# Will this change to a Trainium2 kernel pass its check?

The kernel runs 3 model parts in a row (stable3, qwenmoe, mobilellm) on the 8 cores of one Trainium2 chip. It is written with Tile and Bass and kept as a source tree under src/, which a build step joins into one file. The check builds it, runs it in the instruction-level simulator with the race detector on, and compares the outputs with a reference. The source before the change passes.

## The change

~~~diff
--- a/src/common/matmul.py
+++ /dev/null
@@ -1,6 +0,0 @@
-def accumulate(k, out, pairs, skip=False):
-    last = len(pairs) - 1
-    for i, (lhsT, rhs) in enumerate(pairs):
-        mm = k.nc.tensor.matmul(out, lhsT, rhs, start=i == 0, stop=i == last, skip_group_check=skip)
-    return mm
-
--- /dev/null
+++ b/src/common/pipeline.py
@@ -0,0 +1,28 @@
+def accumulate(k, out, pairs):
+    last = len(pairs) - 1
+    for i, (lhsT, rhs) in enumerate(pairs):
+        mm = k.nc.tensor.matmul(out, lhsT, rhs, start=i == 0, stop=i == last)
+    return mm
+def by_chunks(k, s, chunks, banks, spans, release=False):
+    ready = []
+    for c, (x, w) in enumerate(chunks):
+        last = c == len(chunks) - 1
+        for ps, at in zip(banks, spans):
+            mm = k.nc.tensor.matmul(ps[:], x, w[:, at], start=c == 0, stop=last)
+            if last:
+                ready.append(s.mark("pe", mm))
+        if release:
+            s.free(w, ready[-1] if last else s.mark("pe", mm))
+    return ready
+def copy_in_turn(k, s, banks, ready, outs, first=0):
+    for n, (ps, mark, out) in enumerate(zip(banks, ready, outs)):
+        lane = ("dve", "act")[(first + n) % 2]
+        s.wait(lane, mark)
+        s.mark(lane, k.evac(out, ps[:], lane))
+def through_banks(k, s, pieces):
+    read = {}
+    for bank, ps, pairs, view, out, lane in pieces:
+        s.wait("pe", *read.get(bank, ()))
+        s.wait(lane, s.mark("pe", accumulate(k, ps, pairs)))
+        read[bank] = (s.mark(lane, k.evac(out, view, lane)),)
+
--- a/src/mobilellm/mlp.py
+++ b/src/mobilellm/mlp.py
@@ -1,6 +1,6 @@
 from src.common import rows
 from src.common.gains import columns
-from src.common.matmul import accumulate
+from src.common.pipeline import accumulate
 from src.common.norms import inverse_root_by_steps
 from src.common.section import Section
 from src.common.types import ACT
--- a/src/mobilellm/qkv.py
+++ b/src/mobilellm/qkv.py
@@ -1,5 +1,5 @@
 from src.common.gains import columns
-from src.common.matmul import accumulate
+from src.common.pipeline import accumulate
 from src.common.norms import inverse_root
 from src.common.types import ACT, ALU
 from src.common.views import steps
--- a/src/qwenmoe/down.py
+++ b/src/qwenmoe/down.py
@@ -1,43 +1,30 @@
+from src.common.pipeline import by_chunks, copy_in_turn
 from src.common.section import Section
 from src.qwenmoe.config import BANK, CHUNKS, PARTS, PASS_ON, SPANS
-LAST = len(CHUNKS) - 1
-def rows(c):
-    return PARTS[CHUNKS[c][1]][1]
-def weights(k, name, c):
-    return k.stream["q_{}{}_{}".format(name, *CHUNKS[c])]
+def chunks(k, hidden, load):
+    hidT = k.buf(hidden)
+    return [(hidT[0 : PARTS[part][1], c, :], k.stream[f"q_{load}{x}_{part}"]) for c, (x, part) in enumerate(CHUNKS)]
 def first(k):
     with Section(k, "q_first") as s:
-        twice, part = k.buf("q_twice"), k.buf("q_part")
+        part = k.buf("q_part")
         banks = [k.bank(f"q_first_ps{n}") for n in range(PASS_ON // BANK)]
-        ready = []
-        for c in range(LAST + 1):
-            w = weights(k, "down", c)
-            for n, ps in enumerate(banks):
-                mm = k.nc.tensor.matmul(ps[:], twice[0 : rows(c), c, :], w[:, n * BANK : (n + 1) * BANK], start=c == 0, stop=c == LAST)
-                ready += [s.mark("pe", mm)] if c == LAST else []
-        for n, ps in enumerate(banks):
-            lane = ("dve", "act")[n % 2]
-            s.wait(lane, ready[n])
-            s.mark(lane, k.evac(part[:, n * BANK : (n + 1) * BANK], ps[:], lane))
+        spans = [slice(n * BANK, (n + 1) * BANK) for n in range(PASS_ON // BANK)]
+        ready = by_chunks(k, s, chunks(k, "q_twice", "down"), banks, spans)
+        copy_in_turn(k, s, banks, ready, [part[:, at] for at in spans])
 class Rest:
     def __init__(self, k, n):
-        self.k, self.n = k, n
-        self.name, self.at, self.to, self.width = SPANS[n]
-        self.lane, self.tile = ("dve", "act")[n % 2], None
+        self.k, self.n, self.tile = k, n, None
+        self.load, self.at, self.to, self.width = SPANS[n]
     def products(self, s):
-        k, hidT = self.k, self.k.buf("q_hidT")
-        self.tile = k.bank(f"q_rest_ps{self.n}")
-        for c in range(LAST + 1):
-            w = weights(k, self.name, c)[:, self.at : self.at + self.width]
-            mm = k.nc.tensor.matmul(self.tile[:], hidT[0 : rows(c), c, :], w, start=c == 0, stop=c == LAST)
-        return s.mark("pe", mm)
-    def out(self, s, *marks):
-        s.wait(self.lane, *marks)
-        s.mark(self.lane, self.k.evac(self.k.buf("q_rest")[:, self.to : self.to + self.width], self.k.touch(self.tile)[:], self.lane))
+        self.tile = self.k.bank(f"q_rest_ps{self.n}")
+        return by_chunks(self.k, s, chunks(self.k, "q_hidT", self.load), [self.tile], [slice(self.at, self.at + self.width)])
+    def out(self, s, ready):
+        out = self.k.buf("q_rest")[:, self.to : self.to + self.width]
+        copy_in_turn(self.k, s, [self.k.touch(self.tile)], ready, [out], first=self.n)
     def run(self):
         with Section(self.k, f"q_rest{self.n}") as s:
             self.out(s, self.products(s))
     def copy_out(self):
         with Section(self.k, f"q_rest{self.n}_out") as s:
-            self.out(s)
+            self.out(s, [("pe", 0)])
 
--- a/src/qwenmoe/hand_over.py
+++ b/src/qwenmoe/hand_over.py
@@ -1,3 +1,4 @@
+from src.common.pipeline import through_banks
 from src.common.section import Section
 from src.common.rows import columns
 from src.qwenmoe.config import OWN, PASS_ON, TOKENS, WIDTH
@@ -17,14 +18,12 @@
     exchange.send(k.buf("q_rest")[:], "R (S i) c -> S (R i) c")
 def rows(k):
     with Section(k, "q_rows", banks=(0, 1)) as s:
-        x1, recv, own, read = k.buf("s_own"), k.buf("q_recv2"), k.buf("q_own"), {}
+        x1, recv, own, pieces = k.buf("s_own"), k.buf("q_recv2"), k.buf("q_own"), []
         for n, (lo, hi, row) in enumerate(ROW_SPANS):
-            lane, ps = ("dve", "act")[n % 2], k.bank(f"q_row_ps{n}")[:, 0 : hi - lo]
-            first = row // UPPER * SPLIT
-            s.wait("pe", *read.get(n % 2, ()))
-            k.nc.tensor.matmul(ps, k.const.ident[row : row + OWN, row : row + OWN], x1[row : row + OWN, lo - first : hi - first], start=True, stop=False)
-            s.wait(lane, s.mark("pe", k.nc.tensor.matmul(ps, k.const.sums[0:TOKENS, :], recv[:, lo:hi], start=False, stop=True)))
-            read[n % 2] = (s.mark(lane, k.evac(own[:, lo:hi], ps, lane)),)
+            ps, on, first = k.bank(f"q_row_ps{n}")[:, 0 : hi - lo], slice(row, row + OWN), row // UPPER * SPLIT
+            pairs = [(k.const.ident[on, on], x1[on, lo - first : hi - first]), (k.const.sums[0:TOKENS, :], recv[:, lo:hi])]
+            pieces.append((n % 2, ps, pairs, ps, own[:, lo:hi], ("dve", "act")[n % 2]))
+        through_banks(k, s, pieces)
 def send_rows(k, exchange):
     y1 = k.buf("q_y1")
     exchange.send(k.buf("q_own")[:], lambda r: y1[r * OWN : (r + 1) * OWN, :])
--- a/src/stable3/down.py
+++ b/src/stable3/down.py
@@ -1,18 +1,12 @@
+from src.common.pipeline import by_chunks, copy_in_turn
 from src.common.section import Section
 from src.stable3.config import BANK, BANKS, CHUNKS
 def run(k):
     with Section(k, "s_down") as s:
         hidT, part = k.buf("s_hidT"), k.buf("s_part")
         banks = [k.bank(f"s_down_ps{n}") for n in range(BANKS)]
-        ready = []
-        for c, (_, rows) in enumerate(CHUNKS):
-            w, last = k.stream[f"s_down{c}"], c == len(CHUNKS) - 1
-            for n, ps in enumerate(banks):
-                mm = k.nc.tensor.matmul(ps[:], hidT[0:rows, c, :], w[:, n * BANK : (n + 1) * BANK], start=c == 0, stop=last)
-                ready += [s.mark("pe", mm)] if last or n == BANKS - 1 else []
-            s.free(w, ready[-1])
-        for n, ps in enumerate(banks):
-            lane = ("dve", "act")[n % 2]
-            s.wait(lane, ready[n - BANKS])
-            s.mark(lane, k.evac(part[:, n * BANK : (n + 1) * BANK], ps[:], lane))
+        spans = [slice(n * BANK, (n + 1) * BANK) for n in range(BANKS)]
+        chunks = [(hidT[0:rows, c, :], k.stream[f"s_down{c}"]) for c, (_, rows) in enumerate(CHUNKS)]
+        ready = by_chunks(k, s, chunks, banks, spans, release=True)
+        copy_in_turn(k, s, banks, ready, [part[:, at] for at in spans])
 
--- a/src/stable3/hand_over.py
+++ b/src/stable3/hand_over.py
@@ -1,3 +1,4 @@
+from src.common.pipeline import through_banks
 from src.common.section import Section
 from src.stable3.config import OWN, PIECES, SPLIT, TOKENS, UPPER
 def load(k):
@@ -8,16 +9,14 @@
     own, y0, width = k.buf("s_own"), k.buf("q_y0"), SPLIT // PIECES
     halves = [(0, "dve"), (UPPER, "act")]
     with Section(k, "s_spread", banks=(0, 1, 2, 3)) as s:
-        recv, read = k.buf("s_recv"), {}
+        recv, pieces = k.buf("s_recv"), []
         k.touch(own)
         for n in range(PIECES):
             for h, (row, lane) in enumerate(halves):
                 at, on, bank = n * width, slice(row, row + OWN), 2 * h + n % 2
-                ps = k.bank(f"s_row_ps{bank}")
-                s.wait("pe", *read.get(bank, ()))
-                columns = recv[0:108, h * SPLIT + at : h * SPLIT + at + width]
-                s.wait(lane, s.mark("pe", k.nc.tensor.matmul(ps[:], k.const.split[0:108, :], columns, start=True, stop=True)))
-                read[bank] = (s.mark(lane, k.evac(own[on, at : at + width], ps[on, :], lane)),)
+                ps, columns = k.bank(f"s_row_ps{bank}"), recv[0:108, h * SPLIT + at : h * SPLIT + at + width]
+                pieces.append((bank, ps[:], [(k.const.split[0:108, :], columns)], ps[on, :], own[on, at : at + width], lane))
+        through_banks(k, s, pieces)
     exchange.send_all([(y0[:, h * SPLIT : (h + 1) * SPLIT], own[row : row + OWN, :]) for h, (row, _) in enumerate(halves)], "R i c -> S (R i) c")
 def store(k):
     k.nc.gpsimd.dma_start(k.outs[0][:, :], k.buf("q_y0")[:])
~~~

## Review

The change moves matmul loops into a shared file and replaces the module src.common.matmul. Which files of src/ exist, and where could the tiles and sections be defined?

~~~text
$ wc -l src/*
    1 src/NAME
  206 src/build.py
   37 src/common/arena.py
   44 src/common/consts.py
   17 src/common/exchange.py
   27 src/common/gains.py
   30 src/common/kernel.py
    5 src/common/matmul.py
   28 src/common/norms.py
    3 src/common/rows.py
   39 src/common/section.py
    8 src/common/softmax.py
   29 src/common/stream.py
   19 src/common/to_first.py
    2 src/common/transpose.py
   32 src/common/turn.py
   11 src/common/types.py
    3 src/common/views.py
   27 src/main.py
   18 src/mobilellm/attention.py
   26 src/mobilellm/cache.py
   25 src/mobilellm/config.py
   20 src/mobilellm/enter.py
   29 src/mobilellm/finish.py
   49 src/mobilellm/mix.py
   69 src/mobilellm/mlp.py
   15 src/mobilellm/out_proj.py
   83 src/mobilellm/plan.py
   59 src/mobilellm/qkv.py
   21 src/mobilellm/scores.py
   16 src/mobilellm/tables.py
   14 src/qwenmoe/config.py
   42 src/qwenmoe/down.py
    9 src/qwenmoe/enter.py
   36 src/qwenmoe/gate_up.py
   33 src/qwenmoe/hand_over.py
   20 src/qwenmoe/norm.py
   49 src/qwenmoe/plan.py
  109 src/schedule.py
   13 src/stable3/config.py
   17 src/stable3/down.py
   30 src/stable3/gate_up.py
   23 src/stable3/hand_over.py
   23 src/stable3/norm.py
   33 src/stable3/plan.py
 1449 total
~~~

The list shows 45 files, with src/common/section.py and src/common/kernel.py as the likely home of Section, k.bank and k.evac. What do Section's mark, wait and free do, and how are marks counted?

~~~text
$ cat -n src/common/section.py | sed -n '1,39p'
1	from src.common.arena import BANK
2	from src.common.types import F32, LANES
3	class Section:
4	    def __init__(self, k, name, banks=()):
5	        self.k, self.name, self.numbers, self.banks = k, name, banks, {}
6	        self.counts, self.seen, self.done, self.freed = {}, {}, {}, set()
7	    def __enter__(self):
8	        self.k.touched, self.k.section = {}, self
9	        self.block = self.k.tc.tile_critical(name=self.name, done=self.done)
10	        self.block.__enter__()
11	        self.banks = {n: self.k.touch(self.k.psum.tile([128, 512], F32, name=f"{self.name}{n}", offset=n * BANK)) for n in self.numbers}
12	        return self
13	    def view(self, n, shape, dtype):
14	        view, size = self.banks[n][0 : shape[0], :], 1
15	        view = view.bitcast(dtype) if dtype != F32 else view
16	        for d in shape[1:]:
17	            size *= d
18	        names = "abcd"[: len(shape) - 1]
19	        return view[:, 0:size].rearrange(f"p ({' '.join(names)}) -> p {' '.join(names)}", **dict(zip(names, shape[1:])))
20	    def mark(self, lane, inst):
21	        inst.then_inc(self.k.lanes[lane], 1)
22	        self.counts[lane] = self.counts.get(lane, 0) + 1
23	        return lane, self.counts[lane]
24	    def wait(self, lane, *marks):
25	        for other, n in marks:
26	            if self.seen.get((lane, other), 0) < n:
27	                getattr(self.k.nc, LANES[lane]).wait_ge(self.k.lanes[other], n)
28	                self.seen[lane, other] = n
29	    def free(self, tile, *marks):
30	        self.freed.add(id(tile))
31	        for lane, n in marks:
32	            self.done.setdefault((self.k.lanes[lane], n), []).append(tile)
33	    def __exit__(self, *error):
34	        if not error[0]:
35	            for lane, n in self.counts.items():
36	                rest = [tile for tile in self.k.touched.values() if id(tile) not in self.freed]
37	                self.done.setdefault((self.k.lanes[lane], n), []).extend(rest)
38	        self.k.touched = self.k.section = None
39	        return self.block.__exit__(*error)
~~~

Section lines 20-32 show that mark counts one semaphore per lane within a section, that wait emits wait_ge when the seen count is below the mark, and that free records a tile under a lane count. What do k.bank, k.buf, k.touch and k.evac do when they are called?

~~~text
$ cat -n src/common/kernel.py | sed -n '1,30p'
1	import concourse.bass as bass
2	from src.common.arena import BANK
3	from src.common.types import LANES
4	class Kernel:
5	    def __init__(self, tc, ins, outs, arena):
6	        self.tc, self.nc, self.ins, self.outs, self.arena = tc, tc.nc, ins, outs, arena
7	        self.sbuf = self.psum = self.const = self.stream = self.pid = None
8	        self.tiles, self.turn = {}, 0
9	        self.touched = self.section = None
10	        self.lanes = {lane: tc.alloc_semaphore(f"lane_{lane}") for lane in LANES}
11	        self.ds = bass.ds
12	    def touch(self, tile):
13	        if self.touched is not None:
14	            self.touched[id(tile)] = tile
15	        return tile
16	    def buf(self, name):
17	        if name not in self.tiles:
18	            shape, dtype, _, _ = self.arena.want[name]
19	            self.tiles[name] = self.sbuf.tile(list(shape), dtype, name=name, offset=self.arena.at[name])
20	        return self.touch(self.tiles[name])
21	    def bank(self, name):
22	        shape, dtype, bank = self.arena.psum[name]
23	        if self.section and bank in self.section.banks:
24	            return self.section.view(bank, shape, dtype)
25	        return self.touch(self.psum.tile(list(shape), dtype, name=name, offset=bank * BANK))
26	    def evac(self, out, in_, engine=None):
27	        self.turn += 1
28	        if (engine or ("dve", "act")[self.turn % 2]) == "dve":
29	            return self.nc.vector.tensor_copy(out, in_)
30	        return self.nc.scalar.copy(out, in_)
~~~

Section lines 35-37 also show that tiles in k.touched that were not freed are released at the final count of each lane. Does the lookup k.stream[...] have effects, such as a load or a touch, that depend on when it is made?

~~~text
$ cat -n src/common/stream.py | sed -n '1,29p'
1	from src.common.arena import per_partition
2	IN_FLIGHT = 8
3	class Load:
4	    def __init__(self, name, shape, dtype, pieces):
5	        self.name, self.shape, self.dtype, self.pieces = name, shape, dtype, pieces
6	class Stream:
7	    def __init__(self, k, base, size):
8	        self.k, self.base, self.end, self.at = k, base, base + size, base
9	        self.tiles, self.count = {}, 0
10	        self.sems = [k.tc.alloc_semaphore(f"stream{i}") for i in range(IN_FLIGHT)]
11	    def place(self, size):
12	        size = -(-size // 32) * 32
13	        if self.at + size > self.end:
14	            self.at = self.base
15	        at, self.at = self.at, self.at + size
16	        return at
17	    def tile(self, one):
18	        at = self.place(per_partition(one.shape, one.dtype))
19	        return self.k.sbuf.tile(list(one.shape), one.dtype, name=one.name, offset=at)
20	    def load(self, loads):
21	        for one in loads:
22	            tile = self.tiles[one.name] = self.tile(one)
23	            sem = self.sems[self.count % IN_FLIGHT]
24	            self.count += 1
25	            with self.k.tc.tile_critical(name=f"load_{one.name}", done={(sem, 16 * len(one.pieces)): [tile]}):
26	                for view, src in one.pieces:
27	                    self.k.nc.sync.dma_start(view(tile), src).then_inc(sem, 16)
28	    def __getitem__(self, name):
29	        return self.k.touch(self.tiles[name])
~~~

Kernel lines 21-25 show bank returns a view when the section owns the bank and otherwise allocates a PSUM tile; stream line 29 only touches a stored tile. The change deletes src/common/matmul.py and drops the skip parameter of accumulate. Which lines of src/ import that module, call accumulate or mention skip?

~~~text
$ grep -rnE 'accumulate|common\.matmul|skip' src
src/qwenmoe/hand_over.py:12:        k.nc.tensor.matmul(ps[:, j, :], y0[:, columns(j, step)], k.const.pick_pair, start=j == 0, stop=False, skip_group_check=True)
src/qwenmoe/hand_over.py:14:        k.nc.tensor.matmul(ps[:, j, :], recv[:, columns(j, step)], k.const.sums[0:TOKENS, :], start=False, stop=True, skip_group_check=True)
src/mobilellm/mix.py:28:            nc.tensor.matmul(out, lhsT, rhs, start=u + pair == 0, stop=False, skip_group_check=True)
src/mobilellm/mix.py:34:        mm = nc.tensor.matmul(out, v[:, h, :, :].rearrange("b w e -> b (w e)"), new, start=False, stop=True, skip_group_check=True)
src/mobilellm/mlp.py:3:from src.common.matmul import accumulate
src/mobilellm/mlp.py:20:        done.append(s.mark("pe", accumulate(k, out, [(k.const.ident, half) for half in halves])))
src/mobilellm/mlp.py:44:            mm = accumulate(k, ps[name][:, c, :], [(w[:, j, rows.columns(c, STEP)], h[:, j, :]) for j in range(K)])
src/mobilellm/mlp.py:47:                total = s.mark("pe", accumulate(k, ss[:], [(k.const.ones[:], sq[:, j, :]) for j in range(K)]))
src/mobilellm/mlp.py:67:            mm = accumulate(k, ps[:, j - lo, :], [(w[:, c, rows.columns(j, STEP)], hidT[:, c, :]) for c in range(FC)])
src/mobilellm/finish.py:27:        mm = k.nc.tensor.matmul(ps[:, :, r], yT[:, i * STEP + r, :], k.const.ident, start=r == 0, stop=r == STEP - 1, skip_group_check=True)
src/mobilellm/out_proj.py:11:                mm = k.nc.tensor.matmul(ps[:, j, :], wo[0:n, c, columns(j, STEP)], mixT[0:n, c, :], start=j + c == 0, stop=last, skip_group_check=True)
src/mobilellm/qkv.py:2:from src.common.matmul import accumulate
src/mobilellm/qkv.py:22:        mm = accumulate(k, ps[:, c, :], [(w[:, j, at : at + 128], xg[:, j, :]) for j in range(K)])
src/mobilellm/qkv.py:25:            total = s.mark("pe", accumulate(k, ps_ss[:], [(k.const.ones[:], sq[:, j, :]) for j in range(K)]))
src/mobilellm/qkv.py:53:    v = s.mark("pe", accumulate(k, ps[:], [(xg[:, j, :], wv[:, j, :]) for j in range(K)]))
src/common/matmul.py:1:def accumulate(k, out, pairs, skip=False):
src/common/matmul.py:4:        mm = k.nc.tensor.matmul(out, lhsT, rhs, start=i == 0, stop=i == last, skip_group_check=skip)
~~~

The grep answered that accumulate is called in mobilellm/mlp.py and mobilellm/qkv.py without skip, and both files are redirected. Rest.products now returns a list instead of one mark: which lines of src/ use Rest, products, copy_out or out?

~~~text
$ grep -rnE 'Rest\b|products|copy_out|\.out\(|down\.|hand_over|rests?\b' src
src/qwenmoe/down.py:22:class Rest:
src/qwenmoe/down.py:27:    def products(self, s):
src/qwenmoe/down.py:36:        s.mark(self.lane, self.k.evac(self.k.buf("q_rest")[:, self.to : self.to + self.width], self.k.touch(self.tile)[:], self.lane))
src/qwenmoe/down.py:38:        with Section(self.k, f"q_rest{self.n}") as s:
src/qwenmoe/down.py:39:            self.out(s, self.products(s))
src/qwenmoe/down.py:40:    def copy_out(self):
src/qwenmoe/down.py:41:        with Section(self.k, f"q_rest{self.n}_out") as s:
src/qwenmoe/down.py:42:            self.out(s)
src/qwenmoe/hand_over.py:8:def hand_over(k, step):
src/qwenmoe/hand_over.py:17:    exchange.send(k.buf("q_rest")[:], "R (S i) c -> S (R i) c")
src/qwenmoe/plan.py:22:    a.add("q_rest", (TOKENS, WIDTH), BF16, "q_hand", "m_finish")
src/mobilellm/mlp.py:14:        down(k, s, products(k, s, h_done, sq_done))
src/mobilellm/mlp.py:36:def products(k, s, h_done, sq_done):
src/mobilellm/attention.py:10:        blocks = qkv.rotate(k, s, qkv.products(k, s, xg, sq))
src/mobilellm/qkv.py:16:def products(k, s, xg_done, sq_done):
src/schedule.py:12:import src.qwenmoe.hand_over as q_hand
src/schedule.py:17:import src.stable3.hand_over as s_hand
src/schedule.py:67:    s_down.run(k)
src/schedule.py:82:    q_down.first(k)
src/schedule.py:85:    return [q_down.Rest(k, n) for n in range(5)]
src/schedule.py:86:def mobilellm(k, rest):
src/schedule.py:89:    k.stream.load(m_plan.cache(k, "v") + m_plan.out(k))
src/schedule.py:90:    rest[0].run()
src/schedule.py:91:    rest[1].run()
src/schedule.py:92:    m_attention.run(k, q_hand.hand_over(k, m_config.STEP), rest[2].products)
src/schedule.py:97:    rest[2].copy_out()
src/schedule.py:98:    rest[3].run()
src/schedule.py:99:    rest[4].run()
src/common/section.py:36:                rest = [tile for tile in self.k.touched.values() if id(tile) not in self.freed]
src/common/section.py:37:                self.done.setdefault((self.k.lanes[lane], n), []).extend(rest)
~~~

Kernel line 23 decides between a view and a new PSUM tile by the bank number in the plan. On which banks do q_row_ps, q_rest_ps and q_first_ps lie in src/qwenmoe/plan.py?

~~~text
$ cat -n src/qwenmoe/plan.py | sed -n '1,49p'
1	from src.common import turn
2	from src.common.stream import Load
3	from src.common.types import BF16, F32
4	from src.qwenmoe.config import BANK, BLOCK, BLOCKS, CHUNKS, EXPERTS, K, LOADS, OWN, PARTS, PASS_ON, SPANS, STEP, TOKENS, WIDTH
5	def buffers(a):
6	    a.add("q_gates16", (TOKENS, EXPERTS), BF16, "start", "s_gate_up")
7	    a.add("q_gates", (128, EXPERTS, TOKENS), F32, "s_norm", "q_gate_up")
8	    a.add("q_y0", (TOKENS, 2560), BF16, "s_hand", "end")
9	    a.add("q_sq", (TOKENS, WIDTH), BF16, "q_norm", "q_gate_up")
10	    a.add("q_stat", (TOKENS, 4), F32, "q_norm", "q_gate_up")
11	    a.add("q_diagonal", (TOKENS, TOKENS), F32, "q_norm", "q_gate_up")
12	    a.add("q_r", (128, BLOCKS, TOKENS), F32, "q_norm", "q_gate_up")
13	    turn.buffers(a, "q_xT", K, TOKENS, "q_norm", "q_gate_up")
14	    for i in range(2):
15	        a.add(f"q_gate{i}", (128, len(PARTS), TOKENS), F32, "q_gate_up", "q_gate_up")
16	        a.add(f"q_sg{i}", (128, len(PARTS), TOKENS), F32, "q_gate_up", "q_gate_up")
17	        a.add(f"q_up{i}", (128, len(PARTS), TOKENS), F32, "q_gate_up", "q_gate_up")
18	    a.add("q_hidT", (128, len(CHUNKS), TOKENS), BF16, "q_gate_up", "m_mlp")
19	    a.add("q_twice", (128, len(CHUNKS), TOKENS), BF16, "q_gate_up", "q_down")
20	    a.add("q_part", (TOKENS, PASS_ON), BF16, "q_down", "q_hand")
21	    a.add("q_recv", (TOKENS, PASS_ON), BF16, "start", "q_hand")
22	    a.add("q_rest", (TOKENS, WIDTH), BF16, "q_hand", "m_finish")
23	    a.add("q_recv2", (TOKENS, WIDTH), BF16, "m_out", "m_finish")
24	    a.add("q_own", (OWN, WIDTH), BF16, "m_out", "end")
25	    a.add("q_y1", (TOKENS, WIDTH), BF16, "q_hand", "end")
26	    a.bank("q_r_ps", (128, TOKENS), F32, 4)
27	    a.bank("q_gates_ps", (128, EXPERTS, TOKENS), F32, 5)
28	    for i, name in enumerate(("gate", "up")):
29	        a.bank(f"q_{name}_ps", (128, len(PARTS), TOKENS), F32, i, 2 + i, i, 2 + i)
30	    a.bank("q_first_ps", (TOKENS, BANK), F32, 5, 6, 7)
31	    for n, (bank, span) in enumerate(zip((0, 1, 1, 0, 1), SPANS)):
32	        a.bank(f"q_rest_ps{n}", (TOKENS, span[3]), F32, bank)
33	    a.bank("q_sum_ps", (128, PASS_ON // 128, 12), F32, 0)
34	    a.bank("q_row_ps", (OWN, 512), F32, 0, 1, 0, 1, 0)
35	def gate_up(k, x):
36	    out, n = [], K // LOADS[x]
37	    for name, shared in (("gate", "w_sg"), ("up", "w_su")):
38	        w = k.ins[f"qwenmoe_w_{name}"][x, :, :] if x < EXPERTS else k.ins[f"qwenmoe_{shared}"][:, :]
39	        w = w.rearrange("(p r) f -> p r f", r=STEP)
40	        for s in range(LOADS[x]):
41	            out.append(Load(f"q_{name}{x}_{s}", (128, n, BLOCK), BF16, [(lambda t: t[:], w[:, s * n : (s + 1) * n, :])]))
42	    return out
43	def down(k, name, lo, hi):
44	    out = []
45	    for x, part in CHUNKS:
46	        first, n = PARTS[part]
47	        src = k.ins["qwenmoe_w_down"][x, :, lo:hi] if x < EXPERTS else k.ins["qwenmoe_w_sd"][:, lo:hi]
48	        out.append(Load(f"q_{name}{x}_{part}", (n, hi - lo), BF16, [(lambda t: t[:], src[first : first + n, :])]))
49	    return out
~~~

On which banks do s_row_ps and s_down_ps lie, and with what shapes, in src/stable3/plan.py?

~~~text
$ cat -n src/stable3/plan.py | sed -n '1,33p'
1	from src.common import turn
2	from src.common.stream import Load
3	from src.common.types import BF16, F32
4	from src.stable3.config import BANK, CHUNKS, HIDDEN, K, PIECES, SPLIT, STEP, TOKENS, WIDTH
5	def buffers(a):
6	    a.add("s_x", (TOKENS, WIDTH), BF16, "start", "s_norm")
7	    a.add("s_c", (TOKENS, WIDTH), BF16, "s_norm", "s_norm")
8	    a.add("s_stats", (TOKENS, 5, 6), F32, "s_norm", "s_norm")
9	    a.add("s_mean", (TOKENS, 2), F32, "s_norm", "s_norm")
10	    a.add("s_root", (TOKENS, 2), F32, "s_norm", "s_norm")
11	    turn.buffers(a, "s_hT", K, TOKENS, "s_norm", "s_gate_up")
12	    a.add("s_sg", (128, len(CHUNKS), TOKENS), F32, "s_gate_up", "s_gate_up")
13	    a.add("s_hidT", (128, len(CHUNKS), TOKENS), BF16, "s_gate_up", "s_down")
14	    a.add("s_part", (TOKENS, WIDTH), BF16, "s_down", "s_hand")
15	    a.add("s_recv", (128, WIDTH), BF16, "start", "s_hand")
16	    a.add("s_own", (128, SPLIT), BF16, "s_hand", "end")
17	    for i, name in enumerate(("gate", "up")):
18	        a.bank(f"s_{name}_ps", (128, 5, TOKENS), F32, 2 * i, 2 * i + 1)
19	    a.bank("s_down_ps", (TOKENS, BANK), F32, 3, 4, 5, 6, 7)
20	    a.bank("s_row_ps", (128, SPLIT // PIECES), F32, 0, 1, 2, 3)
21	def gate_up(k):
22	    out, step = [], 128 * STEP
23	    for s in range(K // STEP):
24	        for name in ("gate", "up"):
25	            src = k.ins[f"stable3_w_{name}"][s * step : (s + 1) * step, :].rearrange("(p r) f -> p r f", r=STEP)
26	            out.append(Load(f"s_{name}{s}", (128, STEP, HIDDEN), BF16, [(lambda t: t[:], src)]))
27	    return out
28	def down(k):
29	    out = []
30	    for c, (first, n) in enumerate(CHUNKS):
31	        src = k.ins["stable3_w_down"][first : first + n, :]
32	        out.append(Load(f"s_down{c}", (n, WIDTH), BF16, [(lambda t: t[:], src)]))
33	    return out
~~~

The by_chunks loop depends on CHUNKS having the shape the change unpacks. What are CHUNKS, BANKS, BANK, PIECES and SPLIT in src/stable3/config.py?

~~~text
$ cat -n src/stable3/config.py | sed -n '1,13p'
1	TOKENS = 96
2	WIDTH = 2560
3	HIDDEN = 864
4	K = WIDTH // 128
5	STEP = 5
6	CHUNKS = [(0, 128), (128, 128), (256, 128), (384, 128), (512, 112), (624, 112), (736, 128)]
7	PASS_ON = 2048
8	BANK = 512
9	BANKS = WIDTH // BANK
10	OWN = 12
11	SPLIT = WIDTH // 2
12	UPPER = 64
13	PIECES = 4
~~~

Schedule line 92 hands rest[2].products to m_attention.run, and the method now returns a list of marks rather than one mark, so its use there is open. How does src/mobilellm/attention.py use the value?

~~~text
$ cat -n src/mobilellm/attention.py | sed -n '1,18p'
1	import src.mobilellm.mix as mix
2	import src.mobilellm.out_proj as out_proj
3	import src.mobilellm.qkv as qkv
4	import src.mobilellm.scores as scores
5	from src.common.section import Section
6	from src.common.types import ACT
7	def run(k, ps_x, meanwhile):
8	    with Section(k, "m_attention", banks=(2, 3, 4, 5, 6, 7)) as s:
9	        xg, sq = qkv.norm(k, s, ps_x)
10	        blocks = qkv.rotate(k, s, qkv.products(k, s, xg, sq))
11	        v = qkv.values(k, s)
12	        p, pn = scores.run(k, s, blocks, meanwhile)
13	        pT, pnT = mix.transpose(k, s, p, pn)
14	        mixT = mix.run(k, s, pT, (pnT, v))
15	        out_proj.run(k, s, mixT)
16	    k.nc.scalar.preload_act_table(ACT.Silu)
17	def send(k, exchange):
18	    exchange.send(k.buf("m_z")[:], "R p k b -> S p R k b")
~~~

Attention line 12 passes the products method on as meanwhile to scores.run, so the use of its return value is still open. Does src/mobilellm/scores.py use the result as a mark?

~~~text
$ cat -n src/mobilellm/scores.py | sed -n '1,21p'
1	from src.common.softmax import softmax
2	from src.common.types import ALU
3	from src.mobilellm.config import HALF, HEADS, J, PAST, ROW, ROWS, SCALE, SPAN, UNITS
4	def run(k, s, blocks_done, meanwhile):
5	    nc, qb, kT = k.nc, k.buf("m_qb"), k.buf("m_kT")
6	    ps = k.bank("m_scores_ps")
7	    s.wait("pe", *blocks_done)
8	    for u in range(UNITS):
9	        mm = nc.tensor.matmul(ps[:], qb[:, u, :], kT[:, u, 0:SPAN], start=u == 0, stop=u == UNITS - 1)
10	    s.wait("dve", s.mark("pe", mm))
11	    meanwhile(s)
12	    e, p, pn, stat = k.buf("m_e")[0:ROWS, :], k.buf("m_p"), k.buf("m_pn"), k.buf("m_stat")[0:ROWS, :]
13	    e_done, r_done = softmax(k, s, e, ps[0:ROWS, :], stat, SCALE)
14	    s.wait("pool", e_done, r_done)
15	    pn_done = s.mark("pool", nc.gpsimd.tensor_scalar(pn[0:ROWS, :], k.const.new[0:ROWS, :], e[:, PAST:SPAN], stat[:, 0:1], ALU.mult, ALU.mult))
16	    s.wait("dve", r_done)
17	    for w in range(2):
18	        on = slice(w * ROW, w * ROW + HALF * HEADS)
19	        past = e[on, 0:PAST].rearrange("m (j s) -> m j s", j=J)
20	        p_done = s.mark("dve", nc.vector.tensor_scalar(p[on, :, w, :], past, stat[on, 0:1], None, ALU.mult))
21	    return p_done, pn_done
~~~

Scores line 11 discards the result of meanwhile, so the list from Rest.products reaches a wait in Rest.run alone among the printed callers. The change alters the order in which q_part, q_twice and the banks are first touched in q_first. Where does src/qwenmoe/gate_up.py create q_twice and q_hidT, so that they exist before q_first and the rest sections?

~~~text
$ cat -n src/qwenmoe/gate_up.py | sed -n '1,36p'
1	from src.common.section import Section
2	from src.common.turn import chunk
3	from src.common.types import ACT
4	from src.qwenmoe.norm import factors
5	from src.qwenmoe.config import EXPERTS, K, LOADS, PARTS, TOKENS
6	def run(k, x):
7	    nc, n = k.nc, len(PARTS)
8	    with Section(k, f"q_gate_up{x}") as s:
9	        sg, per_load = k.buf(f"q_sg{x % 2}"), K // LOADS[x]
10	        hidT, twice = (k.buf(name)[:, x * n : (x + 1) * n, :] for name in ("q_hidT", "q_twice"))
11	        ps, read = {}, {}
12	        for i, name in enumerate(("gate", "up")):
13	            ps[name] = k.bank(f"q_{name}_ps{x}")
14	            for j in range(K):
15	                w = k.stream[f"q_{name}{x}_{j // per_load}"]
16	                for c, (at, _) in enumerate(PARTS):
17	                    mm = nc.tensor.matmul(ps[name][:, c, :], w[:, j % per_load, at : at + 128], chunk(k, "q_xT", j, K), start=j + c == 0, stop=j + c == K + n - 2)
18	                if (j + 1) % per_load == 0:
19	                    read[name] = s.mark("pe", mm)
20	                    s.free(w, read[name])
21	        if x == 0:
22	            s.wait("dve", factors(k, s))
23	        gate, up, r = k.buf(f"q_gate{x % 2}"), k.buf(f"q_up{x % 2}"), k.buf("q_r")
24	        factor = [r[:, i : i + 1, :].to_broadcast([128, n, TOKENS]) for i in (EXPERTS, x)]
25	        s.wait("dve", read["gate"])
26	        s.wait("act", s.mark("dve", nc.vector.tensor_mul(gate[:], ps["gate"][:], factor[0])))
27	        silu = s.mark("act", nc.scalar.activation(sg[:], gate[:], ACT.Silu))
28	        s.wait("dve", read["up"])
29	        s.wait("dve", s.mark("dve", nc.vector.tensor_mul(up[:], ps["up"][:], factor[1])), silu)
30	        hid = s.mark("dve", nc.vector.tensor_mul(hidT, up[:], sg[:]))
31	        s.wait("pool", hid)
32	        for half in range(2):
33	            to = twice.rearrange("p c (g h i) -> p c g h i", g=4, h=2)[:, :, :, half, :]
34	            copied = s.mark("pool", nc.gpsimd.tensor_copy(to, hidT[:, :, 0:48].rearrange("p c (g i) -> p c g i", g=4)))
35	        s.free(k.buf("q_hidT"), hid, copied)
36	        s.free(k.buf("q_twice"), copied)
~~~

Gate_up line 10 creates q_hidT and q_twice before q_first, so the new touch order allocates neither later. Neither the effect of done's order nor the default of skip_group_check was shown; both stay open. Bank reuse, marks, releases and callers were worked through on printed lines and showed no difference. Does the changed kernel pass the check?

## Verdict

1. The change moves matmul, mark and copy loops into pipeline.py and makes views and stream lookups earlier. stream.py 28-29 only touches; kernel.py 23-24 returns views, since banks 0-1 (q plan 34) and 0-3 (s plan 20) belong to their sections.
2. Bank reuse: in the removed lines of both hand_over.py files the wait on read[bank] preceded the first matmul. through_banks keeps wait, matmuls, mark, lane wait, copy and piece order.
3. Weight release: s_down marked the last bank's matmul per chunk. by_chunks marks the same instruction, with 6 + 5 = 11 pe marks both ways (7 chunks, 5 banks: s config 6-9). ready[n-5] becomes the five final marks.
4. Rest.products returns a list; scores.py 11 discards it and Rest.run passes it to copy_in_turn. It adds one pe mark, as before, so m_attention counts stay.
5. copy_out's ("pe", 0) emits no wait_ge: section.py 26 tests 0 < 0. The old call emitted none either.
6. Build: grep shows accumulate imported in mlp.py and qkv.py, both redirected, without skip.
7. Open: q_first and products touch tiles in another order, and whether order in done matters was not shown; gate_up.py 10 already created q_twice and q_hidT. The default of skip_group_check was not shown either. This weighs most, but likely comes out harmless.

Forecast: passes.

## The check

~~~text
tile_stack_stable3_qwenmoe_mobilellm.py: 43 modules, 1288 lines
Relative error of output 0 in the simulator: 3.004e-03
Relative error of output 1 in the simulator: 4.413e-03
Relative error of output 2 in the simulator: 5.823e-03
1 passed
~~~

## What the pass rests on

The check passed, with relative errors of 3.004e-03, 4.413e-03 and 5.823e-03, so the pass was confirmed but not its reason. The patch leaves the pe wait in through_banks without marks. Does the race detector then report a matmul against the copy still reading its bank?

The wait of pe on read[bank] in through_banks keeps a matmul from overwriting a PSUM bank before the earlier copy out of it is done. In s_spread, eight pieces share four banks: the fifth (n=2, h=0) starts again on bank 0, which the dve copy of the first piece reads. In q_rows the third span returns to bank 0. The lane waits order each copy after its own matmul, not a later matmul after the copy. Without this wait nothing in the printed section lines orders the copy before the next matmul, so the kernel should fail as a data race, likely first in s_spread.

~~~diff
--- a/src/common/pipeline.py
+++ b/src/common/pipeline.py
@@ -22,7 +22,7 @@
 def through_banks(k, s, pieces):
     read = {}
     for bank, ps, pairs, view, out, lane in pieces:
-        s.wait("pe", *read.get(bank, ()))
+        s.wait("pe")
         s.wait(lane, s.mark("pe", accumulate(k, ps, pairs)))
         read[bank] = (s.mark(lane, k.evac(out, view, lane)),)
 
~~~

Data race: the build likely succeeds and the race detector reports RaceCondition between a PE matmul writing a PSUM bank of s_spread, likely bank 0, and the dve or act copy that reads the same bank.

~~~text
tile_stack_stable3_qwenmoe_mobilellm.py: 43 modules, 1288 lines
E   concourse.bass_interp.WorkerRaceCondition: Worker process crashed during simulation: 1 (exit code 1), 2 (exit code 1), 3 (exit code 1), 4 (exit code 1), 5 (exit code 1), 6 (exit code 1), 7 (exit code 1), 8 (exit code 1)
E   Worker 1 raised bass_rust.PsumBankConflict: PSUM bank conflict (core 0): PE WRITE(s_spread0_742) and the earlier DVE READ(s_spread0_742) both use PSUM bank 0, partitions 0-31, and nothing orders them: the earlier instruction is DVE instruction #29 and engine PE is only synchronized with DVE instructions through #28. Two engines may not access one 2048-byte PSUM bank within the same 32-partition quadrant at the same time, reads included and whether or not their bytes overlap (here partitions 0-11 on DVE and 0-127 on PE): the bank is one single-ported RAM per partition and the hardware does not arbitrate. On trn2 the NEFF runs to completion and NRT reports TRAINIUM_NC_ERROR_TYPE_PSUM_COLLISION (NRT_EXEC_COMPLETED_WITH_ERR, code 1004), a colliding read can return corrupted data and a colliding Activation or DVE write is mostly dropped; measured for every pairing of a PE write, an Activation read or write and a DVE read or write in one block, clean across quadrants and across banks. Order the two with a semaphore wait, or put them on different banks. (neuron-cc's scheduler fences suc
E   Prior Instruction I-748 : DVE TensorCopy wait:S[lane_dve]>=7 out=[dt.bfloat16@s_own_739_set:[[1280, 12], [1, 320]]] in=[dt.float32@s_spread0_742_set:[[512, 12], [1, 320]]]  update:S[lane_dve]++1 layer=timed_kernel
E   Current Instruction I-758 :  PE Matmult out=[dt.float32@s_spread0_742_set:[[512, 128], [1, 320]]] in=[dt.bfloat16@s_recv_171_set+640:[[2560, 108], [1, 320]], dt.bfloat16@consts_117_set+140:[[1048, 108], [1, 128]]] start_tensor_calc=True stop_tensor_calc=True tile_size=(128, 128) tile_position=(0, 0)  update:S[lane_pe]++1 layer=timed_kernel
E   Prior READ AP: PhysicalAccessPattern(ap=[[512, 12], [1, 320]], offset=0, dtype=dt.float32, dynamic_ap_info=None, memref='s_spread0_742', memsetref='s_spread0_742_set', shape_register=None, bass_ap=None)
E   Current WRITE AP: PhysicalAccessPattern(ap=[[512, 128], [1, 320]], offset=0, dtype=dt.float32, dynamic_ap_info=None, memref='s_spread0_742', memsetref='s_spread0_742_set', shape_register=None, bass_ap=None)
E   Prior Instruction Traceback:
E     File "test_sim_stack_stable3_qwenmoe_mobilellm.py", line 1161, in test_tile_stack_stable3_qwenmoe_mobilellm
E       _rtest()
E     File "test_sim_stack_stable3_qwenmoe_mobilellm.py", line 867, in test_tile_stack_stable3_qwenmoe_mobilellm
E       _ret = tile_stack_stable3_qwenmoe_mobilellm_kernel(tc, ins, outs)
E     File "src/main.py:27, in tile_stack_stable3_qwenmoe_mobilellm_kernel
E       schedule__run(tc, ins, outs)
E     File "src/schedule.py:45, in schedule__run
E       schedule__stable3(k)
E     File "src/schedule.py:71, in schedule__stable3
E       stable3_hand_over__spread(k, rows)
E     File "src/stable3/hand_over.py:19, in stable3_hand_over__spread
E       common_pipeline__through_banks(k, s, pieces)
E     File "src/common/pipeline.py:27, in common_pipeline__through_banks
E       read[bank] = (s.mark(lane, k.evac(out, view, lane)),)
E     File "src/common/kernel.py:29, in evac
E       return self.nc.vector.tensor_copy(out, in_)
E   Current Instruction Traceback:
E     File "test_sim_stack_stable3_qwenmoe_mobilellm.py", line 1161, in test_tile_stack_stable3_qwenmoe_mobilellm
E       _rtest()
E     File "test_sim_stack_stable3_qwenmoe_mobilellm.py", line 867, in test_tile_stack_stable3_qwenmoe_mobilellm
E       _ret = tile_stack_stable3_qwenmoe_mobilellm_kernel(tc, ins, outs)
E     File "src/main.py:27, in tile_stack_stable3_qwenmoe_mobilellm_kernel
E       schedule__run(tc, ins, outs)
E     File "src/schedule.py:45, in schedule__run
E       schedule__stable3(k)
E     File "src/schedule.py:71, in schedule__stable3
E       stable3_hand_over__spread(k, rows)
E     File "src/stable3/hand_over.py:19, in stable3_hand_over__spread
E       common_pipeline__through_banks(k, s, pieces)
E     File "src/common/pipeline.py:26, in common_pipeline__through_banks
E       s.wait(lane, s.mark("pe", common_pipeline__accumulate(k, ps, pairs)))
E     File "src/common/pipeline.py:4, in common_pipeline__accumulate
E       mm = k.nc.tensor.matmul(out, lhsT, rhs, start=i == 0, stop=i == last)
E   (The other workers' errors are in this exception's `raised`, and on stderr.)
1 failed
~~~

## Why

In src/common/pipeline.py, through_banks keeps the order of the removed loops in both hand_over.py files: pe waits on read[bank], the mark of the last copy out of that bank, before the next matmul into it. The changed kernel passed. With that wait left without marks, worker 1 raised PsumBankConflict, inside WorkerRaceCondition: a PE write to s_spread0, in PSUM bank 0, was not ordered after the earlier DVE copy, which increments lane_dve. The printed report concerns s_spread, so the runs do not isolate the wait in q_rows, nor by_chunks, copy_in_turn and the weight releases. In these runs, reuse of the s_spread banks held where pe waited for the mark of the earlier copy, and failed on bank 0 where nothing ordered that copy before the next matmul.

Read before the verdict: src/common/section.py:1-39, src/common/kernel.py:1-30, src/common/stream.py:1-29, src/qwenmoe/plan.py:1-49, src/stable3/plan.py:1-33, src/stable3/config.py:1-13, src/mobilellm/attention.py:1-18, src/mobilellm/scores.py:1-21, src/qwenmoe/gate_up.py:1-36.
